# Will this change to a Trainium2 kernel pass its check?

The kernel runs 3 model parts in a row (aimv2, helium, llama1b) on the 8 cores of one Trainium2 chip. It is written with Tile and Bass and kept as a source tree under src/, which a build step joins into one file. The check builds it, runs it in the instruction-level simulator with the race detector on, and compares the outputs with a reference. The source before the change passes.

## The change

~~~diff
--- a/src/common/arena.py
+++ b/src/common/arena.py
@@ -18,7 +18,7 @@
 assert RECEIVE_END <= SLAB
 AIMV2 = SimpleNamespace(
     rows=(0, 1, 2, 3), q=4, k=5, v=6, table=7,
-    scores=(0, 1, 2, 3), weights=(4, 7), mix=(5, 6), project=(7, 1, 2, 3),
+    scores=(0, 1, 2, 3), weights=(4, 7), mix=(5, 6), project=(3, 1, 2, 3),
     gate=(4, 4, 6, 4), up=(5, 5, 7, 5), hidden=(0, 1), third=(4, 4, 6, 4), down=((6, 7), (2, 3), (2, 3), (2, 3)),
     fold=(2, 6, 2, 2), out=(2, 3, 3, 3),
 )
--- a/src/common/gains.py
+++ b/src/common/gains.py
@@ -1,21 +1,19 @@
 from src.common import arena
-from src.common.arena import wide
 from src.common.types import BF16, P
 RAW = {
     "entry": ("aimv2_g_a", 2, 4),
     "first": ("aimv2_g_m", 8, 1),
     "second": ("helium_g_a", 2, 8),
-    "third": ("llama1b_g_a", 8, 2),
+    "third": ("llama1b_g_a", 1, 16),
 }
 GROUPS = (("entry", "first"), ("second", "third"))
 class Gains:
     def __init__(self, arena_, at, end):
         self.raw = {}
-        self.raw["entry"], early = self.place(arena_, "entry", arena.HIDDEN1, arena.HIDDEN1_END)
-        self.raw["second"], _ = self.place(arena_, "second", early, arena.HIDDEN1_END)
-        for name in ("first", "third"):
-            self.raw[name], at = self.place(arena_, name, at, end)
-        self.end = at
+        self.raw["entry"], self.end = self.place(arena_, "entry", at, end)
+        at = arena.HIDDEN1
+        for name in ("first", "second", "third"):
+            self.raw[name], at = self.place(arena_, name, at, arena.HIDDEN1_END)
     def place(self, arena_, name, at, end):
         _, rows, step = RAW[name]
         return arena_.place(f"gain_{name}", [rows, step * P], BF16, at, end)
@@ -26,17 +24,18 @@
 def turn(k, number, which):
     nc, bank, columns, ident = k.nc, k.bank[number], getattr(k.consts, f"gains{which}"), k.consts.ident
     k.take(k.pe, number)
-    at = 0
+    at, total = 0, columns.shape[1]
     for name in GROUPS[which - 1]:
         _, rows, step = RAW[name]
         raw = k.gains.raw[name]
         steps = raw[:].rearrange("a (p b) -> a b p", b=step)
         for b in range(step):
-            inst = nc.tensor.transpose(wide(bank)[:, at : at + rows], steps[:, b, :], ident[0:rows, 0:rows])
+            one = dict(start=at == 0, stop=at + rows == total)
+            inst = nc.tensor.matmul(bank[:, at : at + rows], steps[:, b, :], ident[0:rows, 0:rows], **one)
             at += rows
     mark = k.pe.add(inst)
     k.pe.over(*(k.gains.raw[name] for name in GROUPS[which - 1]))
     k.dve.wait(mark)
-    k.give(k.dve.add(nc.vector.tensor_copy(columns[:], wide(bank)[:, 0:at])), number, f"gains{which}")
+    k.give(k.dve.add(nc.vector.tensor_copy(columns[:], bank[:, 0:total])), number, f"gains{which}")
     k.dve.over(bank)
 
--- a/src/common/stream.py
+++ b/src/common/stream.py
@@ -4,7 +4,7 @@
         self.tc, self.nc = tc, tc.nc
         self.ring = [tc.alloc_semaphore(f"load{i}") for i in range(RING)]
         self.next = 0
-    def load(self, name, loads, queue="sync", after=()):
+    def load(self, name, loads, queue="sync", after=(), cap=None):
         done, count, engine = {}, {}, getattr(self.nc, queue)
         with self.tc.tile_critical(name=name, done=done):
             if after:
@@ -14,7 +14,7 @@
                 i = self.next % RING
                 self.next += 1
                 count[i] = count.get(i, 0) + 16
-                engine.dma_start(dst, src).then_inc(self.ring[i], 16)
+                engine.dma_start(dst, src, **({"max_dma_last_dim": cap} if cap else {})).then_inc(self.ring[i], 16)
                 done.setdefault((self.ring[i], count[i]), []).append(tensor[:])
 def pieces(tensor, dst, src, step):
     n = dst.shape[1]
--- a/src/helium/loads.py
+++ b/src/helium/loads.py
@@ -12,8 +12,9 @@
     loads = [(raw, raw[:], k.ins[name][:, :].rearrange("(t p) c -> p t c", p=P)) for raw, name in ((b.cosn, "helium_cos"), (b.sinn, "helium_sin"))]
     k.stream.load("load_angles", loads)
 def load_front(k, b, after):
-    low, high = rows(k, b, 0), rows(k, b, 1)
-    k.stream.load("load_helium", [*low, *high], after=after)
+    k.stream.load("load_helium", [*rows(k, b, 0), rows(k, b, 1)[0]], after=after)
+def load_upper(k, b, after):
+    k.stream.load("load_helium_up", rows(k, b, 1)[1:], after=after)
 def load_back(k, b, after):
     src = k.ins["helium_w_o"][:, :].rearrange("(k p) c -> p k c", p=P)
     k.stream.load("load_helium_o", pieces(b.wo, b.wo[:], src, 8), after=after)
--- a/src/helium/project.py
+++ b/src/helium/project.py
@@ -9,7 +9,6 @@
     by_tile = out.rearrange("p (i j) -> p j i", j=KT)
     for j in range(KT):
         inst = k.nc.tensor.matmul(by_tile[:, j, :], a.zR[t][:, j, :], b.own[:, rows], start=j == 0, stop=False)
-    k.pe.over(a.zR[t], b.own)
     return inst
 def parts(b, t, h, cols):
     mix = (b.mixa, b.mixb)[h][t]
@@ -19,7 +18,7 @@
     for j, number in enumerate(HALVES):
         inst = residual(k, a, b, t, k.bank[number][:, 0:P], slice(j * P // KT, (j + 1) * P // KT))
     k.pe.add(inst)
-    k.pe.over(*(k.bank[number] for number in HALVES))
+    k.pe.over(a.zR[t], b.own, *(k.bank[number] for number in HALVES))
 def run_second(k, b, t):
     for j, number in enumerate(HALVES):
         inst = matmul.accumulate(k.nc, k.bank[number][:, 0:P], parts(b, t, 0, slice(j * P, (j + 1) * P)), start=False, stop=False)
@@ -45,7 +44,7 @@
     for h in range(HEADS):
         inst = matmul.accumulate(nc, out, parts(b, t, h, slice(0, OUT)), start=False, stop=h == HEADS - 1)
     n = k.pe.add(inst)
-    k.pe.over(b.mixa[t], b.mixb[t], b.wo)
+    k.pe.over(b.mixa[t], b.mixb[t], b.wo, a.zR[t], b.own)
     k.act.wait(n)
     b.at["projected", t] = k.give(k.act.add(nc.scalar.copy(b.ys[t][:], out)), number)
     k.act.over(k.bank[number], b.ys[t])
--- a/src/helium/qkv.py
+++ b/src/helium/qkv.py
@@ -10,8 +10,8 @@
     received, z = z_tile(a, t)
     if part < 2:
         k.take(k.pe, RAW[t][part])
+    k.pe.wait(*(b.at.get(("added", min(part, 1), j)) for j in range(KT)))
     if part == 0:
-        k.pe.wait(*(b.at.get(("added", j)) for j in range(KT)))
         for h in range(HEADS):
             cols = slice(h * P, (h + 1) * P)
             inst = matmul.accumulate(nc, k.bank[first][:, cols], [(column(b.wqkv, j, h * P, P), z[:, j, :]) for j in range(KT)])
--- a/src/helium/weights.py
+++ b/src/helium/weights.py
@@ -1,31 +1,32 @@
 from src.common.types import ACT, ALU, P
-from src.helium.config import GAIN, HEADS, PAIR, TILES
+from src.helium.config import GAIN, HEADS, KT, PAIR, TILES
 Q = HEADS * P
 def column(w, j, c, n):
     m, u = divmod(j, PAIR)
     first, width = (0, Q) if c < Q else (c - c % P, P)
     at = PAIR * first + u * width + c - first
     return w[:, m, at : at + n]
-def scale(k, b, lane, half, tiles):
+def scale(k, b, lane, half, part, tiles):
     tensor = (b.wqkv, b.wtwin)[half]
     k.take(lane, "gains2")
     for i in tiles:
         m, u = divmod(i, PAIR)
         gain = GAIN + 2 * i + half
         g = k.consts.gains2[:, gain : gain + 1]
-        for w in (column(tensor, i, 0, Q), tensor[:, m, PAIR * Q :].rearrange("p (s u c) -> p s u c", s=2, u=PAIR)[:, :, u, :]):
-            if lane is k.act:
-                n = lane.add(k.nc.scalar.activation(w, w, ACT.Copy, scale=g))
-            else:
-                n = lane.add(k.nc.vector.tensor_scalar(w, w, g, None, ALU.mult))
-        b.at["scaled", half, i] = n
+        w = tensor[:, m, PAIR * Q :].rearrange("p (s u c) -> p s u c", s=2, u=PAIR)[:, :, u, :] if part else column(tensor, i, 0, Q)
+        if lane is k.act:
+            n = lane.add(k.nc.scalar.activation(w, w, ACT.Copy, scale=g))
+        else:
+            n = lane.add(k.nc.vector.tensor_scalar(w, w, g, None, ALU.mult))
+        b.at["scaled", half, part, i] = n
     lane.over(tensor)
-def add_up(k, b, pairs):
-    for m in pairs:
-        k.dve.wait(*(b.at.get(("scaled", half, PAIR * m + u)) for half in range(2) for u in range(PAIR)))
-        n = k.dve.add(k.nc.vector.tensor_tensor(b.wqkv[:, m, :], b.wqkv[:, m, :], b.wtwin[:, m, :], ALU.add))
+def add_up(k, b, part):
+    cols = (slice(0, PAIR * Q), slice(PAIR * Q, 2 * PAIR * Q))[part]
+    for m in range(KT // PAIR):
+        k.dve.wait(*(b.at.get(("scaled", half, part, PAIR * m + u)) for half in range(2) for u in range(PAIR)))
+        n = k.dve.add(k.nc.vector.tensor_tensor(b.wqkv[:, m, cols], b.wqkv[:, m, cols], b.wtwin[:, m, cols], ALU.add))
         for u in range(PAIR):
-            b.at["added", PAIR * m + u] = n
+            b.at["added", part, PAIR * m + u] = n
     k.dve.over(b.wqkv, b.wtwin)
 def twice(k, b):
     for i, raw in enumerate((b.cosn, b.sinn)):
--- a/src/llama1b/enter.py
+++ b/src/llama1b/enter.py
@@ -1,6 +1,6 @@
 from src.common import consts, norms
 from src.common.arena import LLAMA1B
-from src.common.types import ALU, CORES, P
+from src.common.types import ALU, P
 from src.llama1b.config import EPS, GAIN, KT, SEQS, STAT
 BANK = LLAMA1B.chain
 def pick(k, b, c):
@@ -16,14 +16,13 @@
     k.give(k.act.add(nc.scalar.copy(c.xs[:], bank[:, 0 : 2 * SEQS].rearrange("p (j c) -> p j c", j=2))), BANK)
     k.act.over(bank, c.xs)
 def send(k, c):
-    k.exchange.gather(c.xR[:], c.xs[:], "R p j c -> S p R j c")
+    k.exchange.gather(c.xR[:], c.xs[:], "R (i v) j c -> S (R i) v j c", v=KT // 2)
 def gain(k, c):
-    columns = k.consts.gains2[:, GAIN : GAIN + KT].rearrange("p (j r) -> p r j", j=2).unsqueeze(3).to_broadcast([P, CORES, 2, SEQS])
-    out = c.xg[:].rearrange("p (r j) b -> p r j b", j=2)[:, :, :, 0:SEQS]
+    columns = k.consts.gains2[:, GAIN : GAIN + KT].unsqueeze(2).to_broadcast([P, KT, SEQS])
+    x, out = c.xR[:].rearrange("p v j c -> p (v j) c"), c.xg[:, :, 0:SEQS]
     k.take(k.dve, "llama tables")
-    c.at["gained"] = k.dve.add(k.nc.vector.tensor_tensor(out, c.xR[:], columns, ALU.mult))
+    c.at["gained"] = k.dve.add(k.nc.vector.tensor_tensor(out, x, columns, ALU.mult))
     k.dve.over(c.xg)
-    x = c.xR[:].rearrange("p r j c -> p (r j) c")
     c.at["squared"] = k.dve.add(k.nc.vector.tensor_tensor(c.sq[:], x, x, ALU.mult))
     k.dve.over(c.xR, c.sq)
 def sums(k, c):
--- a/src/llama1b/loads.py
+++ b/src/llama1b/loads.py
@@ -6,17 +6,16 @@
     n = SEQS // 2
     both = [(c.kc[i], c.kc[i][:], src[:, i * n : (i + 1) * n]) for i in range(2)] if which == "k" else pieces(c.vc, c.vc[:], src, n)
     k.stream.load("load_cache", [both[i] for i in halves], after=after)
-def pairs(ap):
-    return ap.rearrange("(r p j) c -> p r (j c)", p=P, j=2)
+def together(ap):
+    return ap.rearrange("(p u) c -> p u c", p=P)
 def load_queries(k, c, after):
-    k.stream.load("load_llama1b", [(c.wq, c.wq[:].rearrange("p (r j) c -> p r (j c)", j=2), pairs(k.ins["llama1b_w_q"][:, :]))], after=after)
+    k.stream.load("load_llama1b", [(c.wq, c.wq[:], together(k.ins["llama1b_w_q"][:, :]))], after=after, cap=1024)
 def load_angles(k, c):
     raws = ((c.cosn, "cos"), (c.sinn, "sin"))
     k.stream.load("load_llama1b_a", [(raw, raw[:], k.ins[f"llama1b_{name}"][0:1, :].to_broadcast([P, 32])) for raw, name in raws])
 def load_front(k, c, after):
-    ins = k.ins
-    loads = [(c.wkv, c.wkv[:, :, i, :, :].rearrange("p r j c -> p r (j c)"), pairs(ins[f"llama1b_w_{name}"][:, :])) for i, name in enumerate("kv")]
-    k.stream.load("load_llama1b", loads, after=after)
+    loads = [(c.wkv, c.wkv[:, i, :, :], together(k.ins[f"llama1b_w_{name}"][:, :])) for i, name in enumerate("kv")]
+    k.stream.load("load_llama1b", loads, after=after, cap=512)
 def load_back(k, c, after):
     src = k.ins["llama1b_w_o"][:, :].rearrange("(k p) c -> p k c", p=P)
     k.stream.load("load_llama1b_o", pieces(c.wo, c.wo[:], src, 8), after=after)
--- a/src/llama1b/plan.py
+++ b/src/llama1b/plan.py
@@ -8,7 +8,7 @@
     "vc": ([P, SEQS, TILES, HEAD], BF16),
 }
 FRONT_A = {"wq": ([P, KT, HEADS * HEAD], BF16)}
-FRONT_B = {"wkv": ([P, CORES, 2, 2, HEAD], BF16)}
+FRONT_B = {"wkv": ([P, 2, KT, HEAD], BF16)}
 BACK = {"wo": ([P, KT, OUT], BF16)}
 EARLY = {
     "cosn": ([P, 32], BF16),
@@ -39,7 +39,7 @@
     "rsum": ([P, 3], F32),
     "rinv": ([P, 1], F32),
 }
-RECEIVE = {"xR": ([P, CORES, 2, SEQS], BF16), "mixR": ([P, CORES, 2, SEQS], BF16), "yN": ([SEQS, CORES, OUT], BF16)}
+RECEIVE = {"xR": ([P, KT // 2, 2, SEQS], BF16), "mixR": ([P, CORES, 2, SEQS], BF16), "yN": ([SEQS, CORES, OUT], BF16)}
 class Plan(Places):
     def __init__(self, arena_, work_at, receive_at):
         super().__init__(arena_, "l_")
--- a/src/llama1b/qkv.py
+++ b/src/llama1b/qkv.py
@@ -23,7 +23,7 @@
         k.take(k.pe, BANK)
         k.pe.wait(c.at["gained"])
     for first in range(part * KT // 2, (part + 1) * KT // 2, GROUPS):
-        for cols, weights in ((slice(0, q), lambda i: c.wq[:, i, :]), (slice(q, COLUMNS), lambda i: c.wkv[:, i // 2, :, i % 2, :])):
+        for cols, weights in ((slice(0, q), lambda i: c.wq[:, i, :]), (slice(q, COLUMNS), lambda i: c.wkv[:, :, i, :])):
             for g in range(GROUPS):
                 i, rows = first + g, slice(g * GROUP, (g + 1) * GROUP)
                 one = dict(start=i == g and cols.start == 0, stop=i >= KT - GROUPS and cols.start == q)
--- a/src/schedule.py
+++ b/src/schedule.py
@@ -58,7 +58,7 @@
     divide, weights = a_att.divide, a_att.weights
     project, send_x1 = a_project.run, a_project.send
     gain = lambda lane, w, tiles: (a_up.gains, a, lane, w, tiles)
-    scale = lambda lane, half, tiles: (h_weights.scale, b, lane, half, tiles)
+    scale = lambda lane, half, part, tiles: (h_weights.scale, b, lane, half, part, tiles)
     sq, up, sums, roots = a_up.squares, a_up.products, a_up.sums, a_up.roots
     halve, activate, multiply, turn, down, send_down = a_up.halve, a_up.activate, a_up.multiply, a_up.turn, a_down.run, a_down.send
     queries, keys, values = a_qkv.copy_queries, a_qkv.copy_keys, a_qkv.copy_values
@@ -71,17 +71,15 @@
         (divide, a, 2), (weights, a, 2), (warm, 6, 1), (copy, a, 2, act), (exponents, a, 0), (mix, a, 2), (send_mix, a, 2),
         (divide, a, 3), (weights, a, 3), (warm, 5, 2), (copy, a, 3, dve), (mix, a, 3),
         (gains.turn, 4, 2), (divide, a, 0), gain(dve, a.wg, range(1)), (warm, 4, 1),
-        (project, a, 1), (send_x1, a, 1), (send_mix, a, 3), (weights, a, 0), (copy, a, 0, act), gain(dve, a.wg, range(1, 5)), (warm, 4, 2), (mix, a, 0),
-        (project, a, 2), (send_x1, a, 2), (h_loads.load_front, b, [a.x1s[2]]), gain(dve, a.wg, range(5, 8)), gain(act, a.wu, range(4)), (warm, 4, 6),
+        (project, a, 1), (send_x1, a, 1), (h_loads.load_front, b, [a.x1s[1]]), (weights, a, 0), (copy, a, 0, act), gain(dve, a.wg, range(1, 5)), (warm, 4, 2), (mix, a, 0),
+        (project, a, 2), (send_x1, a, 2), gain(dve, a.wg, range(5, 8)), gain(act, a.wu, range(4)), (warm, 4, 6),
         (sq, a, 1, dve), gain(dve, a.wu, range(4, 8)),
         (up, a, 1, 0, range(4)), (sums, a, 1), (roots, a, 1), (up, a, 1, 0, range(4, 8)), (halve, a, 1), (activate, a, 1), (up, a, 1, 1), (multiply, a, 1),
-        (turn, a, 1), (down, a, 1, dve, act), (send_down, a, 1), (project, a, 3), (send_x1, a, 3), (send_mix, a, 0),
-        (sq, a, 2, dve), (up, a, 2, 0), (h_weights.twice, b), (sums, a, 2), (roots, a, 2), scale(dve, 0, range(3)), (halve, a, 2), (activate, a, 2),
-        (up, a, 2, 1), (sq, a, 3, act), scale(dve, 0, (3, 4)), (multiply, a, 2), (h_weights.angles, b, (4, 5)), (warm, 2, 3), (turn, a, 2),
-        scale(act, 1, range(4)), scale(dve, 0, (5, 6, 7)), (warm, 2, 1),
-        (a_fold.run, a, 1), (a_fold.send, a, 1), (h_loads.load_back, b, [a.ys[1]]), (project, a, 0), scale(dve, 1, (5, 6, 7)), (down, a, 2, act, act),
-        (send_down, a, 2), scale(act, 1, (4,)), (h_weights.add_up, b, (0, 1)), (up, a, 3, 0), (sums, a, 3), (roots, a, 3),
-        (h_weights.add_up, b, (3, 2)), (halve, a, 3), (activate, a, 3), (up, a, 3, 1), (send_x1, a, 0), (l_loads.load_queries, c, [a.ys[1]]), (multiply, a, 3), (warm, 7, 1),
+        (turn, a, 1), (down, a, 1, dve, act), (send_down, a, 1), (h_loads.load_upper, b, [a.dns[1]]),
+        (sq, a, 2, dve), (up, a, 2, 0), (h_weights.twice, b), (sums, a, 2), (roots, a, 2), scale(act, 1, 0, range(3)), scale(dve, 0, 0, range(3)), (halve, a, 2), (activate, a, 2),
+        (up, a, 2, 1), scale(dve, 0, 0, (3, 4)), (multiply, a, 2), (h_weights.angles, b, (4, 5)), (warm, 2, 2), (l_qkv.tables, c),
+        (a_fold.run, a, 1), (a_fold.send, a, 1), (turn, a, 2), scale(act, 1, 0, range(3, 8)), scale(dve, 0, 0, (5, 6, 7)), scale(dve, 0, 1, range(8)), (h_weights.add_up, b, 0),
+        (down, a, 2, act, act), (send_down, a, 2), (send_mix, a, 3), (send_mix, a, 0), scale(dve, 1, 1, range(8)), (h_weights.add_up, b, 1),
     ]
 def helium(k, a, b, c):
     act, dve = k.act, k.dve
@@ -91,33 +89,31 @@
     swap, values, table, rotate = h_qkv.swap, h_qkv.values, h_norm.table, h_qkv.rotate
     mix = lambda t, h: [(h_att.mix, b, t, h), (h_att.send, b, t, h)]
     return [
-        (sq, a, b, 0, act),
+        (sq, a, b, 0, act), (h_loads.load_back, b, [a.zR[0]]), (l_loads.load_front, c, [a.zR[0]]),
         (products, a, b, 0, 0), (rounded, b, 0, 0), (sums, b, 0), (roots, b, 0), (products, a, b, 0, 1), (swap, b, 0, 0),
         (products, a, b, 0, 2), (rounded, b, 0, 1), (rotate, b, 0, 0), (swap, b, 0, 1), (values, b, 0), (spread, b, 0), (table, b, 0), (rotate, b, 0, 1),
-        (warm, 4, 3),
-        (scores, b, 0, 0), (scores, b, 0, 1), (exponents, b, 0, 0), (exponents, b, 0, 1), (warm, 5, 5),
-        (divide, b, 0, 0), (divide, b, 0, 1), (weights, b, 0, 0, dve), (weights, b, 0, 1, act), (warm, 5, 1), *mix(0, 0), *mix(0, 1), (fold, a, 2), (send_z, a, 2), (turn, a, 3),
-        (down, a, 3, dve, act), (a_up.squares, a, 0, act), (up, a, 0, 0), (a_up.sums, a, 0), (a_up.roots, a, 0), (a_up.halve, a, 0), (a_up.activate, a, 0),
-        (up, a, 0, 1), (send_down, a, 3), (a_up.multiply, a, 0), (a_fold.all_rows, a, 1, act, 3),
+        (a_project.run, a, 3), (a_project.send, a, 3),
+        (scores, b, 0, 0), (scores, b, 0, 1), (exponents, b, 0, 0), (exponents, b, 0, 1), (fold, a, 2), (warm, 5, 2), (a_up.squares, a, 3, act),
+        (divide, b, 0, 0), (divide, b, 0, 1), (weights, b, 0, 0, dve), (weights, b, 0, 1, act), (warm, 5, 1), *mix(0, 0), *mix(0, 1), (send_z, a, 2), (l_loads.load_queries, c, [b.mixa[0]]),
+        (up, a, 3, 0), (a_up.sums, a, 3), (a_up.roots, a, 3), (a_up.halve, a, 3), (a_up.activate, a, 3), (up, a, 3, 1), (a_up.multiply, a, 3), (a_fold.all_rows, a, 1, act, 3),
         (h_project.run, a, b, 0),
-        (sq, a, b, 1, dve), (l_enter.pick, b, c), (l_enter.send, c), (l_loads.load_front, c, [c.xs]), (l_loads.load_cache, c, "k", [0, 1], [c.xs]), (products, a, b, 1, 0), (rounded, b, 1, 0), (sums, b, 1), (roots, b, 1),
+        (sq, a, b, 1, dve), (l_enter.pick, b, c), (l_enter.send, c), (l_loads.load_cache, c, "k", [0, 1], [c.xs]),
+        (turn, a, 3), (down, a, 3, dve, act), (send_down, a, 3), (products, a, b, 1, 0), (rounded, b, 1, 0), (sums, b, 1), (roots, b, 1),
         (products, a, b, 1, 1), (swap, b, 1, 0), (products, a, b, 1, 2), (rounded, b, 1, 1), (rotate, b, 1, 0), (swap, b, 1, 1), (values, b, 1),
-        (spread, b, 1), (table, b, 1), (rotate, b, 1, 1), (fold, a, 3), (send_z, a, 3),
-        (scores, b, 1, 0), (scores, b, 1, 1), (turn, a, 0), (l_qkv.tables, c),
-        (l_enter.gain, c), (l_loads.load_cache, c, "v", [0, 1], [c.xR]), (l_loads.load_back, c, [c.xR]), (exponents, b, 1, 0), (exponents, b, 1, 1),
+        (spread, b, 1), (table, b, 1), (rotate, b, 1, 1), (a_project.run, a, 0), (a_project.send, a, 0),
+        (scores, b, 1, 0), (scores, b, 1, 1), (exponents, b, 1, 0), (exponents, b, 1, 1), (a_up.squares, a, 0, act),
+        (l_enter.gain, c), (l_loads.load_cache, c, "v", [0, 1], [c.xR]), (l_loads.load_back, c, [c.xR]),
         (l_qkv.products, c, 0), (l_enter.sums, c), (l_enter.roots, c), (l_qkv.scale_tables, c), (divide, b, 1, 0), (divide, b, 1, 1),
-        (l_qkv.products, c, 1), (l_qkv.rotate, c), (weights, b, 1, 0, act), (weights, b, 1, 1, act), keys[0], keys[1], keys[2], *mix(1, 0), *mix(1, 1),
-        (l_scores.spread, c), keys[3], (l_scores.scores, c), (l_scores.exponents, c),
-        (sq, a, b, 2, dve), (products, a, b, 2, 0), (rounded, b, 2, 0), (products, a, b, 2, 1), (sums, b, 2), (roots, b, 2), (l_scores.divide, c),
-        (swap, b, 2, 0), (products, a, b, 2, 2), (l_mix.turn, c), (rounded, b, 2, 1), (rotate, b, 2, 0), (values, b, 2), (spread, b, 2), (swap, b, 2, 1), (table, b, 2),
-        (rotate, b, 2, 1),
-        (h_project.send, b, 0), (outputs.store_y0, a, 1), (outputs.store_y1, b, 0), (l_mix.values, c), (scores, b, 2, 0), (scores, b, 2, 1), (l_mix.lift, c), (l_mix.send, c), (exponents, b, 2, 0),
-        (down, a, 0, act, act), (a_fold.turn_rows, a, 2, 1), (send_down, a, 0), (exponents, b, 2, 1), (divide, b, 2, 0),
-        (weights, b, 2, 0, act), (divide, b, 2, 1), (a_fold.copy_rows, a, 2, dve, 1), *mix(2, 0), (weights, b, 2, 1, dve),
-        (warm, 2, 1), *mix(2, 1), (warm, 2, 1),
-        (h_project.run, a, b, 1), (h_project.send, b, 1), (outputs.store_y0, a, 2),
-        (l_project.run, b, c), (outputs.send_y2, c), (fold, a, 0), (h_project.run_first, a, b, 2), (h_project.run_second, b, 2), (a_fold.rows, a, 0), (a_fold.send_rows, a, 0),
-        (h_project.run_half, b, 2, 0), (h_project.send_half, b, 0), (h_project.run_half, b, 2, 1), (h_project.send_half, b, 1),
+        (l_qkv.products, c, 1), (l_qkv.rotate, c), (weights, b, 1, 0, act), (weights, b, 1, 1, act), (fold, a, 3), (send_z, a, 3), *mix(1, 0), *mix(1, 1),
+        keys[0], keys[1], (l_scores.spread, c), keys[2], keys[3], (l_scores.scores, c), (l_scores.exponents, c),
+        (up, a, 0, 0), (a_up.sums, a, 0), (a_up.roots, a, 0), (l_scores.divide, c), (a_up.halve, a, 0), (a_up.activate, a, 0), (up, a, 0, 1), (l_mix.turn, c),
+        (sq, a, b, 2, dve), (products, a, b, 2, 0), (rounded, b, 2, 0), (l_mix.values, c), (a_up.multiply, a, 0), (products, a, b, 2, 1), (sums, b, 2), (roots, b, 2),
+        (swap, b, 2, 0), (l_mix.lift, c), (l_mix.send, c), (products, a, b, 2, 2), (rounded, b, 2, 1), (rotate, b, 2, 0), (values, b, 2), (spread, b, 2), (swap, b, 2, 1), (table, b, 2),
+        (rotate, b, 2, 1), (turn, a, 0), (h_project.send, b, 0), (outputs.store_y0, a, 1), (outputs.store_y1, b, 0),
+        (scores, b, 2, 0), (scores, b, 2, 1), (exponents, b, 2, 0), (down, a, 0, act, act), (send_down, a, 0), (exponents, b, 2, 1), (divide, b, 2, 0), (divide, b, 2, 1),
+        (h_project.run, a, b, 1), (weights, b, 2, 0, act), (weights, b, 2, 1, dve), *mix(2, 0), *mix(2, 1), (h_project.send, b, 1),
+        (a_fold.all_rows, a, 2, dve, 1), (outputs.store_y0, a, 2), (l_project.run, b, c), (outputs.send_y2, c), (fold, a, 0), (a_fold.rows, a, 0), (a_fold.send_rows, a, 0),
+        (h_project.run_first, a, b, 2), (h_project.run_second, b, 2), (h_project.run_half, b, 2, 0), (h_project.send_half, b, 0), (h_project.run_half, b, 2, 1), (h_project.send_half, b, 1),
         (a_fold.all_rows, a, 3, dve, 0), (outputs.close,), (outputs.store_last, a, b, c),
     ]
 
~~~

## Review

The diff moves gain tiles to HIDDEN1 in src/common/gains.py and changes the AIMV2.project banks in src/common/arena.py. Which byte ranges and banks does the arena file set, and how does place check them?

~~~text
$ cat -n src/common/arena.py | sed -n '1,80p'
1	from types import SimpleNamespace
2	from src.common.types import BF16, F32, P
3	SLAB = 207 * 1024
4	BANKS = 8
5	K = 1024
6	ENTRY, ENTRY_KEYS, ENTRY_END = 0, 16 * K, 24 * K
7	WEIGHTS1, WEIGHTS1_END = 24 * K, 49 * K
8	WORK1, WORK1_END = 49 * K, 88 * K
9	SOFTMAX1 = WORK1
10	HEADS1 = WORK1 + 8 * K
11	HIDDEN1, HIDDEN1_END = WORK1 + 12 * K, WORK1 + 12 * K + 7040
12	DOWN1 = WORK1_END - 11 * K
13	WEIGHTS2, WEIGHTS2_END = 88 * K, 112 * K
14	TWIN2, TWIN2_END = WEIGHTS2 + 8 * K, WEIGHTS2 + 16 * K
15	WORK2, WORK2_END = 112 * K, 132 * K
16	CONSTS, CONSTS_END = 132 * K, 136 * K
17	RECEIVE, RECEIVE_END = 136 * K, 206 * K
18	assert RECEIVE_END <= SLAB
19	AIMV2 = SimpleNamespace(
20	    rows=(0, 1, 2, 3), q=4, k=5, v=6, table=7,
21	    scores=(0, 1, 2, 3), weights=(4, 7), mix=(5, 6), project=(7, 1, 2, 3),
22	    gate=(4, 4, 6, 4), up=(5, 5, 7, 5), hidden=(0, 1), third=(4, 4, 6, 4), down=((6, 7), (2, 3), (2, 3), (2, 3)),
23	    fold=(2, 6, 2, 2), out=(2, 3, 3, 3),
24	)
25	HELIUM = SimpleNamespace(
26	    norm=(1, 0), raw=((6, 7), (6, 7), (4, 5)), swapped=(4, 5, 7), scores=((6, 7), (6, 7), (4, 5)), weights=(0, 1), project=(2, 5), halves=(7, 6),
27	)
28	LLAMA1B = SimpleNamespace(chain=3, qkv=2, past=2, values=2, keys=(6, 4, 5, 2))
29	class Arena:
30	    def __init__(self, nc, stack):
31	        self.nc = nc
32	        self.slab = stack.enter_context(nc.sbuf_tensor("slab", [P, SLAB // 2], BF16))
33	        self.base = nc.sbuf_base - SLAB
34	        self.bank = [stack.enter_context(nc.psum_tensor(f"bank{i}", [P, 512], F32)) for i in range(BANKS)]
35	        self.used = {}
36	    def place(self, name, shape, dtype, at, end=SLAB):
37	        size = 2 if dtype == BF16 else 4
38	        for n in shape[1:]:
39	            size *= n
40	        assert at % 64 == 0 and at + size <= end, (name, at, size, end)
41	        tensor = self.nc.alloc_sbuf_tensor_at(name, list(shape), dtype, offset=self.base + at)
42	        self.used[name] = (at, at + size)
43	        return tensor, -(-(at + size) // 64) * 64
44	    def lay(self, places, at, end, prefix=""):
45	        out = {}
46	        for name, (shape, dtype) in places.items():
47	            out[name], at = self.place(prefix + name, shape, dtype, at, end)
48	        return out, at
49	def wide(bank):
50	    return bank.bitcast(BF16)
~~~

The arena puts HIDDEN1 at 61 K to 61 K plus 7040 and WEIGHTS2 at 88 K; place checks that the start is a multiple of 64 and that the tile fits before the end. The diff puts gains first, second and third at HIDDEN1. Which aimv2 tiles lie there?

~~~text
$ cat -n src/aimv2/plan.py | sed -n '1,80p'
1	from src.aimv2.config import HIDDEN, KT, PARTS, STEP, TILES, TOKENS
2	from src.common import arena
3	from src.common.places import Places, per
4	from src.common.types import BF16, CORES, F32, P
5	ENTRY = {
6	    **per(TILES, "x", [P, KT * P], BF16),
7	    **per(2, "junk", [P, KT * P], BF16),
8	    "diag": ([P, 2, TILES, P], BF16),
9	    "table": ([P, TOKENS], F32),
10	}
11	TURNED = {"hT": ([P, KT, TOKENS], BF16)}
12	SQUARES = per(TILES, "sq", [P, KT, P], BF16)
13	WEIGHTS = {
14	    **per(PARTS, "w1", [P, 2, STEP, P], BF16),
15	    "w1v": ([P, KT, P], BF16),
16	    "wo": ([P, KT, P], BF16),
17	    "wg": ([P, KT, HIDDEN], BF16),
18	    "wu": ([P, KT, HIDDEN], BF16),
19	    "wd": ([P, 3, KT * P], BF16),
20	}
21	SOFTMAX = {**per(TILES, "P", [P, TOKENS], BF16), **per(TILES, "PT", [P, TILES, P], BF16)}
22	HEADS = {
23	    "qT": ([P, TOKENS], BF16),
24	    "kT": ([P, TOKENS], BF16),
25	    "v": ([P, TILES, P], BF16),
26	}
27	ROWS = {
28	    **per(2, "tanh", [P, HIDDEN], F32),
29	    **per(2, "gate", [P, HIDDEN], F32),
30	    **per(2, "hid", [P, HIDDEN], BF16),
31	}
32	WORK = {
33	    "xs": ([P, TILES, P], BF16),
34	    **per(TILES, "mixs", [P, P], BF16),
35	    **per(TILES, "x1f", [P, P], F32),
36	    **per(TILES, "x1s", [P, P], BF16),
37	    **per(TILES, "ys", [P, P], BF16),
38	    **per(TILES, "yn", [P, P], BF16),
39	    "ssq": ([P, TILES], F32),
40	    "r": ([P, TILES], F32),
41	    "high": ([P, TILES], BF16),
42	    "low": ([P, TILES], F32),
43	    **per(TILES, "nmax", [P, 1], F32),
44	    **per(TILES, "rsum", [P, 1], F32),
45	    **per(TILES, "rinv", [P, 1], F32),
46	    **per(TILES, "mean", [P, 1], F32),
47	    **per(TILES, "rh", [P, 1], F32),
48	    **per(TILES, "c", [P, 1], F32),
49	}
50	DOWN = {**per(TILES, "dns", [P, KT, P], BF16), **per(TILES, "hidT", [P, 3, P], BF16)}
51	RECEIVE = {
52	    **per(TILES, "mixR", [P, CORES, P], BF16),
53	    **per(TILES, "x1R", [P, CORES, P], BF16),
54	    **per(TILES, "dnR", [P, CORES, P], BF16),
55	    **per(TILES - 1, "zR", [P, CORES, P], BF16),
56	    **per(TILES, "yN", [P, CORES, P], BF16),
57	}
58	class Plan(Places):
59	    def __init__(self, arena_):
60	        super().__init__(arena_, "a_")
61	        self.at = {}
62	        self.lay(ENTRY, arena.ENTRY, arena.ENTRY_KEYS)
63	        self.lay(TURNED, arena.ENTRY_KEYS, arena.ENTRY_END)
64	        self.lay(SQUARES, arena.ENTRY_KEYS, arena.ENTRY_END)
65	        self.lay(WEIGHTS, arena.WEIGHTS1, arena.WEIGHTS1_END)
66	        self.lay(SOFTMAX, arena.SOFTMAX1, arena.HEADS1)
67	        self.lay(HEADS, arena.HEADS1, arena.HIDDEN1)
68	        self.lay(ROWS, arena.HIDDEN1, arena.HIDDEN1_END)
69	        self.lay(WORK, arena.HIDDEN1_END, arena.DOWN1)
70	        self.lay(DOWN, arena.DOWN1, arena.WORK1_END)
71	        self.receive_end = self.receive(RECEIVE, arena.RECEIVE, arena.RECEIVE_END)
~~~

The plan puts ROWS (tanh, gate, hid) at HIDDEN1, and SOFTMAX, HEADS, WORK elsewhere, so of these aimv2 groups only ROWS shares the new gain bytes. The changed turn uses take, over and wait, and the changed load fills a done dict. Where are these and the Stream, Gains and Lane classes defined?

~~~text
$ grep -rnE '^class |def (over|take|give|wait|add|turn|receive|gather|lay|free)|Gains\(|gains|Stream\(|WORK2|WEIGHTS2|TWIN2' src
src/aimv2/norm.py:5:def turn(k, p, t):
src/aimv2/config.py:11:def turn_of(t):
src/aimv2/plan.py:58:class Plan(Places):
src/aimv2/fold.py:17:def turn_rows(k, p, t, number):
src/aimv2/mlp_up.py:6:def gains(k, p, lane, w, tiles):
src/aimv2/mlp_up.py:8:        g = k.consts.gains1[:, GAIN_M + i : GAIN_M + i + 1]
src/aimv2/mlp_up.py:59:def turn(k, p, t):
src/aimv2/loads.py:2:from src.common import gains
src/aimv2/loads.py:10:    k.stream.load("load_gains", [gains.load(k, "entry"), gains.load(k, "first")], queue="scalar")
src/aimv2/loads.py:22:        gains.load(k, "second"), gains.load(k, "third"),
src/aimv2/qkv.py:8:    return k.consts.gains1[:, column : column + 1]
src/aimv2/qkv.py:9:def gains_qk(k, p):
src/aimv2/qkv.py:15:def gains_v(k, p):
src/schedule.py:12:from src.common import arena, consts, exchange, gains
src/schedule.py:37:        k.gains = gains.Gains(k.arena, k.consts.end, arena.CONSTS_END)
src/schedule.py:51:        (gains.turn, 7, 1), (warm, 7, 1), CUT,
src/schedule.py:60:    gain = lambda lane, w, tiles: (a_up.gains, a, lane, w, tiles)
src/schedule.py:66:        (a_qkv.gains_qk, a), (a_qkv.gains_v, a), (a_norm.diagonals, a), (a_qkv.products_qk, a),
src/schedule.py:73:        (gains.turn, 4, 2), (divide, a, 0), gain(dve, a.wg, range(1)), (warm, 4, 1),
src/common/arena.py:13:WEIGHTS2, WEIGHTS2_END = 88 * K, 112 * K
src/common/arena.py:14:TWIN2, TWIN2_END = WEIGHTS2 + 8 * K, WEIGHTS2 + 16 * K
src/common/arena.py:15:WORK2, WORK2_END = 112 * K, 132 * K
src/common/arena.py:29:class Arena:
src/common/arena.py:44:    def lay(self, places, at, end, prefix=""):
src/common/gains.py:11:class Gains:
src/common/gains.py:24:    raw = k.gains.raw[name]
src/common/gains.py:26:def turn(k, number, which):
src/common/gains.py:27:    nc, bank, columns, ident = k.nc, k.bank[number], getattr(k.consts, f"gains{which}"), k.consts.ident
src/common/gains.py:32:        raw = k.gains.raw[name]
src/common/gains.py:38:    k.pe.over(*(k.gains.raw[name] for name in GROUPS[which - 1]))
src/common/gains.py:40:    k.give(k.dve.add(nc.vector.tensor_copy(columns[:], wide(bank)[:, 0:at])), number, f"gains{which}")
src/common/core.py:5:class Core(Lanes):
src/common/core.py:12:        self.stream = Stream(tc)
src/common/core.py:15:    def take(self, lane, *names):
src/common/core.py:21:    def wait_for(self, lane, *names):
src/common/core.py:24:    def give(self, mark, *names):
src/common/stream.py:2:class Stream:
src/common/lanes.py:4:class Mark:
src/common/lanes.py:14:class Lane:
src/common/lanes.py:20:    def add(self, inst):
(68 lines in all)
~~~

The grep named the definitions: Lane in src/common/lanes.py, take and give in src/common/core.py. The schedule hunk reorders many steps, so the order in the unchanged parts matters. What does src/schedule.py list around the changed hunks?

~~~text
$ cat -n src/schedule.py | sed -n '16,92p'
16	from src.helium import attention as h_att
17	from src.helium import loads as h_loads
18	from src.helium import norm as h_norm
19	from src.helium import plan as h_plan
20	from src.helium import project as h_project
21	from src.helium import qkv as h_qkv
22	from src.helium import weights as h_weights
23	from src.llama1b import cache as l_cache
24	from src.llama1b import enter as l_enter
25	from src.llama1b import loads as l_loads
26	from src.llama1b import mix as l_mix
27	from src.llama1b import plan as l_plan
28	from src.llama1b import project as l_project
29	from src.llama1b import qkv as l_qkv
30	from src.llama1b import scores as l_scores
31	def run(tc, ins, outs):
32	    with ExitStack() as stack:
33	        k = Core(tc, ins, outs, stack)
34	        a = a_plan.Plan(k.arena)
35	        b = h_plan.Plan(k.arena, a.receive_end)
36	        c = l_plan.Plan(k.arena, b.work_end, b.receive_end)
37	        k.gains = gains.Gains(k.arena, k.consts.end, arena.CONSTS_END)
38	        with exchange.opened(tc, a.received + b.received + c.received, 32) as k.exchange, tc.manual_schedule():
39	            play(k, "enter", enter(k, a, b, c))
40	            play(k, "aimv2", aimv2(k, a, b, c))
41	            play(k, "helium", helium(k, a, b, c))
42	def enter(k, a, b, c):
43	    dve = k.dve
44	    turn, copy, squares = a_norm.turn, a_norm.copy, a_norm.squares
45	    return [
46	        (a_loads.load_entry, a),
47	        (consts.first,), (warm, 7, 3), CUT,
48	        (consts.rest,), (h_weights.constants, b), CUT,
49	        (a_loads.load_mlp, a), (a_loads.load_own, a), (h_project.load_own, b), (h_loads.load_angles, b), (l_loads.load_angles, c),
50	        (warm, 7, 4), (turn, a, 0), (copy, a, 0, dve), (squares, a, 0), (warm, 7, 3), CUT,
51	        (gains.turn, 7, 1), (warm, 7, 1), CUT,
52	        (turn, a, 1), (copy, a, 1, dve), (squares, a, 1), (turn, a, 2), (copy, a, 2, dve), (squares, a, 2), (warm, 7, 1),
53	        (turn, a, 3), (copy, a, 3, dve), (squares, a, 3), (warm, 7, 4), (a_norm.roots, a),
54	    ]
55	def aimv2(k, a, b, c):
56	    act, dve = k.act, k.dve
57	    scores, exponents, copy, mix, send_mix = a_att.scores, a_att.exponents, a_att.copy, a_att.mix, a_att.send
58	    divide, weights = a_att.divide, a_att.weights
59	    project, send_x1 = a_project.run, a_project.send
60	    gain = lambda lane, w, tiles: (a_up.gains, a, lane, w, tiles)
61	    scale = lambda lane, half, tiles: (h_weights.scale, b, lane, half, tiles)
62	    sq, up, sums, roots = a_up.squares, a_up.products, a_up.sums, a_up.roots
63	    halve, activate, multiply, turn, down, send_down = a_up.halve, a_up.activate, a_up.multiply, a_up.turn, a_down.run, a_down.send
64	    queries, keys, values = a_qkv.copy_queries, a_qkv.copy_keys, a_qkv.copy_values
65	    return [
66	        (a_qkv.gains_qk, a), (a_qkv.gains_v, a), (a_norm.diagonals, a), (a_qkv.products_qk, a),
67	        (a_qkv.products_v, a, range(6)), (queries, a, 1, 1), (keys, a), (queries, a, 2, 2),
68	        (scores, a, 1), (a_qkv.products_v, a, (6, 7)), (scores, a, 2), (scores, a, 3), (exponents, a, 1), (values, a),
69	        (queries, a, 0, 1), (scores, a, 0), (exponents, a, 2),
70	        (warm, 4, 2), (divide, a, 1), (weights, a, 1), (exponents, a, 3), (warm, 5, 2), (copy, a, 1, dve), (mix, a, 1), (send_mix, a, 1),
71	        (divide, a, 2), (weights, a, 2), (warm, 6, 1), (copy, a, 2, act), (exponents, a, 0), (mix, a, 2), (send_mix, a, 2),
72	        (divide, a, 3), (weights, a, 3), (warm, 5, 2), (copy, a, 3, dve), (mix, a, 3),
73	        (gains.turn, 4, 2), (divide, a, 0), gain(dve, a.wg, range(1)), (warm, 4, 1),
74	        (project, a, 1), (send_x1, a, 1), (send_mix, a, 3), (weights, a, 0), (copy, a, 0, act), gain(dve, a.wg, range(1, 5)), (warm, 4, 2), (mix, a, 0),
75	        (project, a, 2), (send_x1, a, 2), (h_loads.load_front, b, [a.x1s[2]]), gain(dve, a.wg, range(5, 8)), gain(act, a.wu, range(4)), (warm, 4, 6),
76	        (sq, a, 1, dve), gain(dve, a.wu, range(4, 8)),
77	        (up, a, 1, 0, range(4)), (sums, a, 1), (roots, a, 1), (up, a, 1, 0, range(4, 8)), (halve, a, 1), (activate, a, 1), (up, a, 1, 1), (multiply, a, 1),
78	        (turn, a, 1), (down, a, 1, dve, act), (send_down, a, 1), (project, a, 3), (send_x1, a, 3), (send_mix, a, 0),
79	        (sq, a, 2, dve), (up, a, 2, 0), (h_weights.twice, b), (sums, a, 2), (roots, a, 2), scale(dve, 0, range(3)), (halve, a, 2), (activate, a, 2),
80	        (up, a, 2, 1), (sq, a, 3, act), scale(dve, 0, (3, 4)), (multiply, a, 2), (h_weights.angles, b, (4, 5)), (warm, 2, 3), (turn, a, 2),
81	        scale(act, 1, range(4)), scale(dve, 0, (5, 6, 7)), (warm, 2, 1),
82	        (a_fold.run, a, 1), (a_fold.send, a, 1), (h_loads.load_back, b, [a.ys[1]]), (project, a, 0), scale(dve, 1, (5, 6, 7)), (down, a, 2, act, act),
83	        (send_down, a, 2), scale(act, 1, (4,)), (h_weights.add_up, b, (0, 1)), (up, a, 3, 0), (sums, a, 3), (roots, a, 3),
84	        (h_weights.add_up, b, (3, 2)), (halve, a, 3), (activate, a, 3), (up, a, 3, 1), (send_x1, a, 0), (l_loads.load_queries, c, [a.ys[1]]), (multiply, a, 3), (warm, 7, 1),
85	    ]
86	def helium(k, a, b, c):
87	    act, dve = k.act, k.dve
88	    scores, exponents, divide, weights, keys = h_att.scores, h_att.exponents, h_att.divide, h_att.weights, l_cache.steps(k, c)
89	    up, turn, down, send_down, fold, send_z = a_up.products, a_up.turn, a_down.run, a_down.send, a_fold.run, a_fold.send
90	    sq, products, sums, roots, rounded, spread = h_norm.squares, h_qkv.products, h_norm.sums, h_norm.roots, h_qkv.rounded, h_norm.spread
91	    swap, values, table, rotate = h_qkv.swap, h_qkv.values, h_norm.table, h_qkv.rotate
92	    mix = lambda t, h: [(h_att.mix, b, t, h), (h_att.send, b, t, h)]
~~~

The same grep named src/common/lanes.py for Lane and Mark. The diff moves calls to over, wait and add in several files. How do add, over and wait make order, and what does over release to the scheduler?

~~~text
$ cat -n src/common/lanes.py | sed -n '1,75p'
1	from contextlib import contextmanager
2	from dataclasses import dataclass
3	@dataclass(frozen=True)
4	class Mark:
5	    lane: "Lane"
6	    section: int
7	    n: int
8	def flat(marks):
9	    for m in marks:
10	        if isinstance(m, tuple):
11	            yield from flat(m)
12	        elif m is not None:
13	            yield m
14	class Lane:
15	    def __init__(self, tc, engine, name):
16	        self.engine, self.sem = engine, tc.alloc_semaphore(name)
17	        self.n, self.section, self.done = 0, 0, None
18	    def begin(self, section, done):
19	        self.n, self.section, self.done = 0, section, done
20	    def add(self, inst):
21	        inst.then_inc(self.sem, 1)
22	        self.n += 1
23	        return Mark(self, self.section, self.n)
24	    def wait(self, *marks):
25	        last = {}
26	        for m in flat(marks):
27	            if m.section == self.section and m.n > last.get(m.lane.sem.num, m).n - 1:
28	                last[m.lane.sem.num] = m
29	        for m in last.values():
30	            self.engine.wait_ge(m.lane.sem, m.n)
31	    def over(self, *tensors):
32	        self.done.setdefault((self.sem, self.n), []).extend(t[:] for t in tensors)
33	class Lanes:
34	    def __init__(self, tc):
35	        nc = tc.nc
36	        self.tc, self.sections = tc, 0
37	        self.touched = {}
38	        self.pe = Lane(tc, nc.tensor, "pe")
39	        self.act = Lane(tc, nc.scalar, "act")
40	        self.dve = Lane(tc, nc.vector, "dve")
41	        self.pool = Lane(tc, nc.gpsimd, "pool")
42	        self.all = (self.pe, self.act, self.dve, self.pool)
43	    @contextmanager
44	    def section(self, name):
45	        self.sections += 1
46	        self.touched.clear()
47	        done = {}
48	        for lane in self.all:
49	            lane.begin(self.sections, done)
50	        with self.tc.tile_critical(name=name, done=done):
51	            yield
52	            for lane in self.all:
53	                if lane.n:
54	                    lane.over(*self.touched.values())
~~~

Lane waits hold only inside a section, and over hands tiles to the scheduler at the current count. Aimv2 and helium are each played from one list with loads and sends in it. What do take and give guard in src/common/core.py?

~~~text
$ cat -n src/common/core.py | sed -n '1,70p'
1	from src.common.arena import Arena
2	from src.common.consts import Consts
3	from src.common.lanes import Lanes
4	from src.common.stream import Stream
5	class Core(Lanes):
6	    def __init__(self, tc, ins, outs, stack):
7	        super().__init__(tc)
8	        self.nc, self.ins, self.outs = tc.nc, ins, outs
9	        self.arena = Arena(tc.nc, stack)
10	        self.bank = self.arena.bank
11	        self.consts = Consts(self.arena, self.touched)
12	        self.stream = Stream(tc)
13	        self.exchange = None
14	        self.held, self.busy = {}, set()
15	    def take(self, lane, *names):
16	        self.wait_for(lane, *names)
17	        for name in names:
18	            if isinstance(name, int):
19	                assert name not in self.busy, f"bank {name} is still in use"
20	                self.busy.add(name)
21	    def wait_for(self, lane, *names):
22	        assert not self.busy & set(names), f"of banks {names} one is still in use"
23	        lane.wait(*(self.held.get(name) for name in names))
24	    def give(self, mark, *names):
25	        for name in names:
26	            self.held[name] = mark
27	            self.busy.discard(name)
28	        return mark
~~~

Core.py defines take and give for banks and for other names; the placement of llama1b tiles is still unknown, and the diff changes wkv, xR and the schedule of load_queries and load_front. Which byte ranges do wq, wkv, wo and the caches take in src/llama1b/plan.py?

~~~text
$ cat -n src/llama1b/plan.py | sed -n '1,70p'
1	from src.common import arena
2	from src.common.places import Places, per
3	from src.common.types import BF16, CORES, F32, P
4	from src.llama1b.config import GROUP, HEAD, HEADS, KT, OUT, PAIRS, PAST, QUARTERS, ROWS, SEQS, TILES
5	CACHE = {
6	    **per(2, "kc", [P, SEQS // 2, TILES, HEAD], BF16),
7	    "keysT": ([P, PAIRS, PAST], BF16),
8	    "vc": ([P, SEQS, TILES, HEAD], BF16),
9	}
10	FRONT_A = {"wq": ([P, KT, HEADS * HEAD], BF16)}
11	FRONT_B = {"wkv": ([P, CORES, 2, 2, HEAD], BF16)}
12	BACK = {"wo": ([P, KT, OUT], BF16)}
13	EARLY = {
14	    "cosn": ([P, 32], BF16),
15	    "sinn": ([P, 32], BF16),
16	    "xs": ([P, 2, SEQS], BF16),
17	    "ownT": ([SEQS, QUARTERS, P], BF16),
18	    "mixq": ([P, QUARTERS, HEAD], BF16),
19	    "trigr": ([P, 2, 2, 32], F32),
20	}
21	TURN_A = {"turnA": ([P, HEADS + 1, HEAD], F32), "vnew": ([SEQS, HEAD], BF16)}
22	TURN_B = {"turnB": ([P, HEADS + 1, HEAD], F32), "knew": ([P, SEQS], BF16)}
23	TURNED = {"turned": ([P, HEADS + 1, HEAD], BF16)}
24	SPREAD = {
25	    "spread": ([P, PAIRS * GROUP], BF16),
26	    "trig": ([P, 2, 2, 32], F32),
27	    "vparts": ([P, HEAD], BF16),
28	}
29	TAIL = {
30	    "sq": ([P, KT, SEQS], BF16),
31	    "xg": ([P, KT, GROUP], BF16),
32	    "weights": ([P, PAST + SEQS], BF16),
33	    "weightsT": ([P, TILES, ROWS], BF16),
34	    "mixs": ([P, 2, SEQS], BF16),
35	    "ys": ([SEQS, OUT], BF16),
36	    "mean": ([P, 1], F32),
37	    "r": ([P, 1], F32),
38	    "nmax": ([P, 3], F32),
39	    "rsum": ([P, 3], F32),
40	    "rinv": ([P, 1], F32),
41	}
42	RECEIVE = {"xR": ([P, CORES, 2, SEQS], BF16), "mixR": ([P, CORES, 2, SEQS], BF16), "yN": ([SEQS, CORES, OUT], BF16)}
43	class Plan(Places):
44	    def __init__(self, arena_, work_at, receive_at):
45	        super().__init__(arena_, "l_")
46	        self.at = {}
47	        self.lay(CACHE, arena.ENTRY, arena.ENTRY_END)
48	        self.lay(FRONT_A, arena.TWIN2, arena.TWIN2_END)
49	        self.lay(SPREAD, self.lay(FRONT_B, arena.WEIGHTS1, arena.WEIGHTS1 + 4 * arena.K), arena.WEIGHTS1 + 6 * arena.K)
50	        self.lay(BACK, arena.RECEIVE, arena.RECEIVE + 8 * arena.K)
51	        self.lay(EARLY, work_at, arena.WORK2_END)
52	        rows = arena.HIDDEN1
53	        self.lay(TURN_A, rows, rows + 1408)
54	        self.lay(TURN_B, rows + 2 * 1408, rows + 3 * 1408)
55	        self.lay(TURNED, rows + 4 * 1408, rows + 4 * 1408 + 704)
56	        self.lay(TAIL, self.receive(RECEIVE, receive_at, arena.RECEIVE_END), arena.SLAB)
~~~

CACHE is laid from arena.ENTRY to ENTRY_END and a.sq at ENTRY_KEYS, while the new list puts load_cache v between squares(a, 0) and sums(a, 0). Which tile does squares write and sums read in src/aimv2/mlp_up.py, and on which engines?

~~~text
$ cat -n src/aimv2/mlp_up.py | sed -n '1,78p'
1	from src.aimv2.config import EPS, GAIN_M, HID, HIDDEN, KT, STAT, turn_of
2	from src.common import norms
3	from src.common.arena import AIMV2, wide
4	from src.common.types import ACT, ALU, P
5	GATE, UP, TURN = AIMV2.gate, AIMV2.up, AIMV2.hidden
6	def gains(k, p, lane, w, tiles):
7	    for i in tiles:
8	        g = k.consts.gains1[:, GAIN_M + i : GAIN_M + i + 1]
9	        if lane is k.act:
10	            n = lane.add(k.nc.scalar.activation(w[:, i, :], w[:, i, :], ACT.Copy, scale=g))
11	        else:
12	            n = lane.add(lane.engine.tensor_scalar(w[:, i, :], w[:, i, :], g, None, ALU.mult))
13	        p.at["gained", id(w), i] = n
14	    lane.over(w)
15	def squares(k, p, t, lane):
16	    p.at["squared", t] = norms.square(k, lane, p.sq[t][:], p.x1R[t][:])
17	    lane.over(p.x1R[t], p.sq[t])
18	def products(k, p, t, part, tiles=range(KT)):
19	    nc, (number, w) = k.nc, ((GATE[t], p.wg), (UP[t], p.wu))[part]
20	    bank = k.bank[number]
21	    if tiles[0] == 0:
22	        k.take(k.pe, number)
23	    for j in tiles:
24	        k.pe.wait(p.at.get(("gained", id(w), j)))
25	        inst = nc.tensor.matmul(bank[:, 0:HIDDEN], p.x1R[t][:, j, :], w[:, j, :], start=j == 0, stop=j == KT - 1)
26	    p.at["multiplied", t, part] = k.pe.add(inst)
27	    k.pe.over(p.x1R[t], w, bank)
28	def sums(k, p, t):
29	    p.at["summed", t] = norms.sums(k, TURN[turn_of(t) % 2], p.sq[t], STAT, p.at["squared", t])
30	def roots(k, p, t):
31	    p.at["rooted", t] = norms.root(k, TURN[turn_of(t) % 2], p.mean[t], p.rh[t], 4 * EPS, p.at["summed", t])
32	def halve(k, p, t):
33	    k.dve.wait(p.at["rooted", t])
34	    p.at["halved", t] = k.dve.add(k.nc.vector.scalar_tensor_tensor(p.c[t][:], p.rh[t][:], 2.0, p.rh[t][:], ALU.mult, ALU.mult))
35	    k.dve.over(p.rh[t], p.c[t])
36	def activate(k, p, t):
37	    nc, i = k.nc, turn_of(t) % 2
38	    gate = k.bank[GATE[t]]
39	    k.take(k.act, ("tanh", i))
40	    k.act.wait(p.at["multiplied", t, 0], p.at["rooted", t])
41	    n = k.act.add(nc.scalar.activation(p.tanh[i][:], gate[:, 0:HIDDEN], ACT.Tanh, scale=p.rh[t][:]))
42	    k.act.over(p.rh[t])
43	    k.take(k.dve, ("gate", i))
44	    k.dve.wait(n)
45	    n = k.dve.add(nc.vector.scalar_tensor_tensor(p.gate[i][:], p.tanh[i][:], 1.0, gate[:, 0:HIDDEN], ALU.add, ALU.mult))
46	    p.at["gated", t] = k.give(n, GATE[t], ("tanh", i))
47	    k.dve.over(gate, p.tanh[i], p.gate[i])
48	def multiply(k, p, t):
49	    nc, i = k.nc, turn_of(t) % 2
50	    up = k.bank[UP[t]]
51	    k.take(k.dve, ("hid", i))
52	    k.dve.wait(p.at["multiplied", t, 1], p.at["gated", t], p.at["halved", t])
53	    for j, (first, w) in enumerate(HID):
54	        cols = slice(first, first + w)
55	        n = k.dve.add(nc.vector.scalar_tensor_tensor(p.hid[i][:, cols], up[:, cols], p.c[t][:], p.gate[i][:, cols], ALU.mult, ALU.mult))
56	        p.at["hidden", t, j] = n
57	    k.give(n, UP[t], ("gate", i))
58	    k.dve.over(up, p.gate[i], p.c[t], p.hid[i])
59	def turn(k, p, t):
60	    nc, i = k.nc, turn_of(t) % 2
61	    for j, (first, w) in enumerate(HID):
62	        number = (TURN[i], TURN[1 - i], AIMV2.third[t])[j]
63	        out = wide(k.bank[number])[0:w, 0:P]
64	        k.take(k.pe, number)
65	        k.pe.wait(p.at["hidden", t, j])
66	        n = k.pe.add(nc.tensor.transpose(out, p.hid[i][:, first : first + w], k.consts.ident[:]))
67	        k.act.wait(n)
68	        p.at["turned", t, j] = k.give(k.act.add(nc.scalar.copy(p.hidT[t][0:w, j, :], out)), number)
69	        k.act.over(k.bank[number], p.hidT[t])
70	    k.give(n, ("hid", i))
71	    k.pe.over(p.hid[i])
~~~

In src/aimv2/mlp_up.py squares writes sq[t] on the lane given, sums passes sq[t] to norms.sums, so sq[0] must live across load_cache v if the bytes overlap. What sizes SEQS, TILES, PAIRS and KT, who uses CUT and play, and where do the helium tiles and CONSTS lie?

~~~text
$ grep -rnE '^(SEQS|TILES|PAIRS|PAST|KT|HEAD|HEADS|HIDDEN|P|CORES|TOKENS|GROUP|OUT|CUT|ROWS)\b.*=|CUT|def play|self\.lay\(|\.lay\(|\.sq\b|\bkeysT|"gains[12]"|def turn_of|\.vc\b' src
src/aimv2/config.py:1:TOKENS, WIDTH, HEAD, HIDDEN = 512, 1024, 128, 352
src/aimv2/config.py:2:TILES = TOKENS // 128
src/aimv2/config.py:4:KT = WIDTH // 128
src/aimv2/config.py:11:def turn_of(t):
src/aimv2/plan.py:22:HEADS = {
src/aimv2/plan.py:27:ROWS = {
src/aimv2/plan.py:62:        self.lay(ENTRY, arena.ENTRY, arena.ENTRY_KEYS)
src/aimv2/plan.py:63:        self.lay(TURNED, arena.ENTRY_KEYS, arena.ENTRY_END)
src/aimv2/plan.py:64:        self.lay(SQUARES, arena.ENTRY_KEYS, arena.ENTRY_END)
src/aimv2/plan.py:65:        self.lay(WEIGHTS, arena.WEIGHTS1, arena.WEIGHTS1_END)
src/aimv2/plan.py:66:        self.lay(SOFTMAX, arena.SOFTMAX1, arena.HEADS1)
src/aimv2/plan.py:67:        self.lay(HEADS, arena.HEADS1, arena.HIDDEN1)
src/aimv2/plan.py:68:        self.lay(ROWS, arena.HIDDEN1, arena.HIDDEN1_END)
src/aimv2/plan.py:69:        self.lay(WORK, arena.HIDDEN1_END, arena.DOWN1)
src/aimv2/plan.py:70:        self.lay(DOWN, arena.DOWN1, arena.WORK1_END)
src/aimv2/mlp_up.py:16:    p.at["squared", t] = norms.square(k, lane, p.sq[t][:], p.x1R[t][:])
src/aimv2/mlp_up.py:17:    lane.over(p.x1R[t], p.sq[t])
src/aimv2/mlp_up.py:29:    p.at["summed", t] = norms.sums(k, TURN[turn_of(t) % 2], p.sq[t], STAT, p.at["squared", t])
src/outputs.py:14:    early = a.mixR + a.x1R + a.dnR + a.zR + b.mixa + b.mixb + b.yN[:1] + [c.xR, c.mixR, *c.kc, c.vc, c.wo, c.wq, c.wkv, b.wo]
src/schedule.py:14:from src.common.play import CUT, play
src/schedule.py:47:        (consts.first,), (warm, 7, 3), CUT,
src/schedule.py:48:        (consts.rest,), (h_weights.constants, b), CUT,
src/schedule.py:50:        (warm, 7, 4), (turn, a, 0), (copy, a, 0, dve), (squares, a, 0), (warm, 7, 3), CUT,
src/schedule.py:51:        (gains.turn, 7, 1), (warm, 7, 1), CUT,
src/common/consts.py:19:    "gains1": ([P, 16], F32),
src/common/consts.py:20:    "gains2": ([P, 32], F32),
src/common/consts.py:24:        self.tensors, self.end = arena_.lay(PLACES, arena.CONSTS, arena.CONSTS_END)
src/common/places.py:7:        tensors, at = self.arena.lay(places, at, end, self.prefix)
src/common/places.py:16:        at = self.lay(places, at, end)
src/common/types.py:8:P = 128
src/common/types.py:9:CORES = 8
src/common/play.py:1:CUT = "cut"
src/common/play.py:3:def play(k, name, steps):
src/common/play.py:14:        if step == CUT:
src/llama1b/mix.py:37:            inst = nc.tensor.matmul(mix[32 * q : 32 * q + HEADS, block(g)], weights, c.vc[:, b, t, :], start=False, stop=last)
src/llama1b/mix.py:39:    pe.over(c.vnew, c.ownT, c.weightsT, c.vc)
src/llama1b/config.py:1:SEQS, WIDTH, HEAD, HEADS, PAST = 16, 2048, 64, 4, 512
src/llama1b/config.py:2:KT = 16
src/llama1b/config.py:3:TILES = PAST // 128
src/llama1b/config.py:4:PAIRS = SEQS // 2
(75 lines in all)
~~~

SEQS 16, TILES 4, HEAD 64, PAIRS 8, PAST 512: kc take 2 times 4096, keysT 8192, so vc starts at 16384 with 8192 bytes, over all of a.sq. The helium places did not show. How does src/common/play.py split a list at loads?

~~~text
$ cat -n src/common/play.py | sed -n '1,50p'
1	CUT = "cut"
2	OUTSIDE = ("send", "store", "load", "close")
3	def play(k, name, steps):
4	    inside, count = [], 0
5	    def flush():
6	        nonlocal count
7	        if inside:
8	            with k.section(f"{name}{count}"):
9	                for fn, *args in inside:
10	                    fn(k, *args)
11	            inside.clear()
12	            count += 1
13	    for step in steps:
14	        if step == CUT:
15	            flush()
16	        elif step[0].__name__.split("__")[-1].startswith(OUTSIDE):
17	            flush()
18	            step[0](k, *step[1:])
19	        else:
20	            inside.append(step)
21	    flush()
~~~

In src/common/play.py a load step flushes the open section, so load_cache v falls between the section writing a.sq[0] and the one reading it. How does the library treat a read of a tensor whose bytes a later tensor at the same address has written?

~~~text
$ grep -rnE '(stale|overwrit|uninitiali[sz]ed|unwritten|another tensor|different tensor|overlapping|clobber)' lib/concourse
(library or docs, not printed)
~~~

The library lines that came back did not show how such a read is treated. What do the docs say of overlapping alloc_sbuf_tensor_at tensors?

~~~text
$ grep -rnE '(sbuf_tensor_at|manual_schedule|overlap.*(tile|tensor|address|byte)|same (bytes|address|memory)|after (its )?release|released (tile|slot)|deadlock|tile_critical)' docs
(library or docs, not printed)
~~~

By 02-tile.md, for critical sections with done=, tensors that alloc_sbuf_tensor_at puts on common bytes under differing names count as aliases (not one whose SBTensorHandle the kernel builds itself), and Tile orders their accesses at the edges of such a section and outside its body as it would overlapping ones to a single tensor; the lines found did not show how the simulator treats a read of bytes that another tensor wrote. Open: the helium tile placement, room for the 1024-byte entry gain behind the constants, and the body of exchange.gather. Does the check fail on the read of a.sq[0] after load_cache v?

## Verdict

1. The change moves gains, splits the helium weight load, changes the llama1b layouts and reorders src/schedule.py. 2. Deciding bytes: src/llama1b/plan.py:5-9 and 47 lay kc (2 x 4096), keysT (8192) and vc (8192) from ENTRY, so vc is 16384 to 24576. src/aimv2/plan.py:12 and 64 lay sq[0] to sq[3] from ENTRY_KEYS, 16384, at 2048 bytes each; vc covers sq[0]. 3. The old helium list runs squares, products and sums of tile 0 before load_cache v. 4. The new list runs squares(a, 0), then load_cache v, and sums(a, 0) later. src/common/play.py:16-18 flushes at a load, so the write of sq[0] precedes the vc load and norms.sums gets sq[0] in a later section. The mark "squared" of src/aimv2/mlp_up.py:29 is from an earlier section and adds no wait (lanes.py:27). 5. If Tile keeps the written order of these aliases at the section edges, the read likely waits for the vc load and finds vc data: no race, but bytes of another tensor. Wrong or NaN values would be the consequence. 6. Gains at HIDDEN1 take 256 + 2048 + 4096 = 6400 of 7040 bytes. Tile 0 likely uses the second tanh, gate and hid buffers, away from turnA and turnB. 7. Open, weighed lower: entry gain room, helium placement, the gather pattern.

Forecast: bad read.

## The check

~~~text
tile_stack_aimv2_helium_llama1b.py: 45 modules, 1735 lines
E   concourse.bass_interp.WorkerFailure: Worker process crashed during simulation: 1 (exit code 1), 2 (exit code 1), 3 (exit code 1), 4 (exit code 1), 5 (exit code 1), 6 (exit code 1), 7 (exit code 1), 8 (exit code 1)
E   Worker 1 raised RuntimeError: Attempt to read data for sbuf tensor timed_kernel/a_sq0_118 (id: 31) accessed memory that's potentially conflicting with
E     - timed_kernel/l_vc_307 (debug: Some(OpDebugInfo(OpDebugInfoData { op_name: None, tensorizer_id: None, filename: Some("tile_stack_aimv2_helium_llama1b.py"), lineno: Some(56), bass_funcname: Some("common_arena__Arena.place"), kernel_name: Some("test_tile_stack_aimv2_helium_llama1b:timed_kernel"), 
E    [len(self.mem_ids) = 255]
E   caused by RuntimeError: in instruction I-2069: OpDebugInfo(OpDebugInfoData { op_name: None, tensorizer_id: None, filename: Some("tile_stack_aimv2_helium_llama1b.py"), lineno: Some(303), bass_funcname: Some("common_matmul__accumulate"), kernel_name: Some("test_tile_stack_aimv2_helium_llama1b:timed_kernel"), 
E   (The other workers' errors are in this exception's `raised`, and on stderr.)
1 failed
~~~

## Finding the cause

The run stopped on the read of a_sq0 that conflicts with l_vc, in common_matmul accumulate, as the layout gave. The V load has to come after sums(a, 0). On which lines of the changed tree do load_cache and sums of tile 0 stand?

~~~text
$ grep -rnE 'load_cache|a_up\.sums, a, 0|l_mix\.values, c|def values|def divide|def exponents|def scores|def sums|def root' src
src/aimv2/norm.py:26:def roots(k, p):
src/aimv2/attention.py:5:def scores(k, p, t):
src/aimv2/attention.py:12:def exponents(k, p, t):
src/aimv2/attention.py:15:def divide(k, p, t):
src/aimv2/mlp_up.py:28:def sums(k, p, t):
src/aimv2/mlp_up.py:30:def roots(k, p, t):
src/schedule.py:100:        (sq, a, b, 1, dve), (l_enter.pick, b, c), (l_enter.send, c), (l_loads.load_cache, c, "k", [0, 1], [c.xs]),
src/schedule.py:105:        (l_enter.gain, c), (l_loads.load_cache, c, "v", [0, 1], [c.xR]), (l_loads.load_back, c, [c.xR]),
src/schedule.py:109:        (up, a, 0, 0), (a_up.sums, a, 0), (a_up.roots, a, 0), (l_scores.divide, c), (a_up.halve, a, 0), (a_up.activate, a, 0), (up, a, 0, 1), (l_mix.turn, c),
src/schedule.py:110:        (sq, a, b, 2, dve), (products, a, b, 2, 0), (rounded, b, 2, 0), (l_mix.values, c), (a_up.multiply, a, 0), (products, a, b, 2, 1), (sums, b, 2), (roots, b, 2),
src/common/attention.py:4:def exponents(k, number, keys, nmax, weights, total, scored, scale=None):
src/common/attention.py:21:def divide(k, keys, weights, total, inverse, powered):
src/common/softmax.py:4:def exponents(nc, out, scores, negated, total, scale=1.0):
src/common/softmax.py:6:def divide(k, p, total, inverse):
src/common/norms.py:14:def sums(k, number, sq, stat, squared):
src/common/norms.py:21:def root(k, number, mean, r, eps, summed):
src/llama1b/mix.py:24:def values(k, c):
src/llama1b/enter.py:28:def sums(k, c):
src/llama1b/enter.py:35:def roots(k, c):
src/llama1b/scores.py:39:def scores(k, c):
src/llama1b/scores.py:56:def exponents(k, c):
src/llama1b/scores.py:70:def divide(k, c):
src/llama1b/loads.py:4:def load_cache(k, c, which, halves, after):
src/llama1b/loads.py:8:    k.stream.load("load_cache", [both[i] for i in halves], after=after)
src/helium/norm.py:11:def sums(k, b, t):
src/helium/norm.py:14:def roots(k, b, t):
src/helium/attention.py:7:def scores(k, b, t, h):
src/helium/attention.py:15:def exponents(k, b, t, h):
src/helium/attention.py:21:def divide(k, b, t, h):
src/helium/qkv.py:38:def values(k, b, t):
~~~

The V load is on src/schedule.py:105, sums(a, 0) and roots(a, 0) on 109, and l_mix.values on 110. Moving the load cuts the section there. Which tiles and banks do norms.sums and norms.root hand over?

~~~text
$ cat -n src/common/norms.py | sed -n '1,45p'
1	from src.common import matmul
2	from src.common.types import ACT, ALU
3	def square_rows(nc, junk, ssq, x, width):
4	    return nc.scalar.activation(junk, x, ACT.Square, scale=width**-0.5, accum_out=ssq)
5	def add_eps(engine, out, mean, eps):
6	    return engine.tensor_scalar(out, mean, eps, None, ALU.add)
7	def inverse_root(k, r, shifted):
8	    exponent = k.consts.exponent[0 : r.shape[0], 0 : r.shape[1]]
9	    return k.nc.gpsimd.tensor_tensor(r, shifted, exponent, ALU.pow)
10	def square(k, lane, sq, x):
11	    if lane is k.act:
12	        return lane.add(k.nc.scalar.activation(sq, x, ACT.Square))
13	    return lane.add(k.nc.vector.tensor_tensor(sq, x, x, ALU.mult))
14	def sums(k, number, sq, stat, squared):
15	    bank, column, rows = k.bank[number], k.consts.stat[:, stat : stat + 1], sq.shape[2]
16	    k.take(k.pe, number)
17	    k.pe.wait(squared)
18	    n = k.pe.add(matmul.accumulate(k.nc, bank[0:rows, 0:1], [(sq[:, j, :], column) for j in range(sq.shape[1])]))
19	    k.pe.over(sq, bank)
20	    return n
21	def root(k, number, mean, r, eps, summed):
22	    bank, rows = k.bank[number], mean.shape[0]
23	    k.dve.wait(summed)
24	    n = k.give(k.dve.add(add_eps(k.nc.vector, mean[:], bank[0:rows, 0:1], eps)), number)
25	    k.dve.over(bank)
26	    k.pool.wait(n)
27	    n = k.pool.add(inverse_root(k, r[:], mean[:]))
28	    k.pool.over(mean, r)
29	    return n
~~~

The llama1b softmax runs on both sides of the new section edge, with exponents before it and divide after it. Which tiles does src/llama1b/scores.py hand over?

~~~text
$ cat -n src/llama1b/scores.py | sed -n '1,80p'
1	from src.common import softmax
2	from src.common.arena import LLAMA1B
3	from src.common.types import ACT, ALU
4	from src.llama1b.config import GROUP, GROUPS, HEAD, HEADS, PAST, SCALE, SEQS
5	TURN, PASTS, NEW = LLAMA1B.chain, LLAMA1B.past, LLAMA1B.chain
6	V = (HEADS + 1) * SEQS
7	def spread(k, c):
8	    nc, pe, act, dve = k.nc, k.pe, k.act, k.dve
9	    bank, groups = k.bank[TURN], k.consts.groups
10	    k.take(pe, TURN)
11	    pe.wait(c.at["rotated"])
12	    out = bank[:, 0:V].rearrange("p (h b) -> p h b", h=HEADS + 1)
13	    for h in range(HEADS + 1):
14	        for s in range(2):
15	            nc.tensor.matmul(out[s * HEAD : (s + 1) * HEAD, h, :], c.turned[:, h, :], groups[:], start=h == 0, stop=h == HEADS)
16	    pe.wait(c.at["vparts"])
17	    n = pe.add(nc.tensor.matmul(bank[0:SEQS, V : V + HEAD], groups[:], c.vparts[:], start=True, stop=True))
18	    pe.over(c.turned, c.vparts)
19	    matrix = c.spread[:].rearrange("p (g x) -> p g x", g=GROUPS)
20	    done = []
21	    for s, lane in enumerate((act, dve)):
22	        lane.wait(n)
23	        k.take(lane, "llama tables")
24	        rows = slice(s * HEAD, (s + 1) * HEAD)
25	        for u in range(2):
26	            at = (GROUP + 8) * u + 4 * s
27	            dst, src = matrix[rows, :, at : at + HEADS], out[rows, 0:HEADS, 2 * u + s :: 4].rearrange("p h g -> p g h")
28	            if lane is act:
29	                lane.add(nc.scalar.activation(dst, src, ACT.Copy, scale=SCALE))
30	            else:
31	                lane.add(nc.vector.tensor_scalar(dst, src, SCALE, None, ALU.mult))
32	        copy = nc.scalar.copy if lane is act else nc.vector.tensor_copy
33	        done.append(lane.add(copy(c.knew[rows, :], out[rows, HEADS, :])))
34	        if lane is act:
35	            done.append(lane.add(copy(c.vnew[:], bank[0:SEQS, V : V + HEAD])))
36	            c.at["vnew"] = done[-1]
37	        lane.over(bank, c.spread, c.knew, c.vnew)
38	    c.at["spread"] = k.give(tuple(done), TURN)
39	def scores(k, c):
40	    nc, pe = k.nc, k.pe
41	    past, new, ident = k.bank[PASTS], k.bank[NEW], k.consts.ident
42	    rows = lambda g: slice(g * GROUP, (g + 1) * GROUP)
43	    stationary = lambda g, u: c.spread[:, (2 * g + u) * GROUP : (2 * g + u + 1) * GROUP]
44	    k.take(pe, PASTS, NEW)
45	    pe.wait(c.at["spread"], *(c.at[x] for x in c.at if x[0] == "keys"))
46	    for u in range(2):
47	        for g in range(GROUPS):
48	            inst = nc.tensor.matmul(past[rows(g), :], stationary(g, u), c.keysT[:, 2 * g + u, :], start=u == 0, stop=u == 1)
49	    c.at["scored"] = pe.add(inst)
50	    nc.tensor.matmul(new[:, 0:SEQS], ident[:], k.consts.own_key[:], start=True, stop=False)
51	    for u in range(2):
52	        for g in range(GROUPS):
53	            inst = nc.tensor.matmul(new[rows(g), 0:SEQS], stationary(g, u), c.knew[:], start=False, stop=u == 1)
54	    c.at["scored new"] = pe.add(inst)
55	    pe.over(c.spread, c.knew, c.keysT, past, new)
56	def exponents(k, c):
57	    nc, act, dve = k.nc, k.act, k.dve
58	    past, new = k.bank[PASTS], k.bank[NEW]
59	    dve.wait(c.at["scored"])
60	    dve.add(softmax.negated_max(nc, c.nmax[:, 0:1], past[:]))
61	    dve.wait(c.at["scored new"])
62	    n = dve.add(softmax.negated_max(nc, c.nmax[:, 1:2], new[:, 0:SEQS]))
63	    dve.wait(n)
64	    n = dve.add(nc.vector.tensor_tensor(c.nmax[:, 2:3], c.nmax[:, 0:1], c.nmax[:, 1:2], ALU.min))
65	    act.wait(n)
66	    act.add(softmax.exponents(nc, c.weights[:, 0:PAST], past[:], c.nmax[:, 2:3], c.rsum[:, 0:1]))
67	    n = act.add(softmax.exponents(nc, c.weights[:, PAST:], new[:, 0:SEQS], c.nmax[:, 2:3], c.rsum[:, 1:2]))
68	    c.at["powered"] = k.give(n, PASTS, NEW)
69	    act.over(past, new, c.nmax, c.weights, c.rsum)
70	def divide(k, c):
71	    nc, dve = k.nc, k.dve
72	    dve.wait(c.at["powered"])
73	    n = dve.add(nc.vector.tensor_tensor(c.rsum[:, 2:3], c.rsum[:, 0:1], c.rsum[:, 1:2], ALU.add))
74	    dve.wait(n)
75	    c.at["weighed"] = softmax.divide(k, c.weights[:], c.rsum[:, 2:3], c.rinv[:])
76	    dve.over(c.weights, c.rsum, c.rinv)
~~~

The same edge also sits between l_scores.spread and l_mix.values, which is the reader of c.vc found so far. What does src/llama1b/mix.py read and wait for in turn and values?

~~~text
$ cat -n src/llama1b/mix.py | sed -n '1,60p'
1	from src.common.arena import LLAMA1B, wide
2	from src.common.types import P
3	from src.llama1b.config import GROUPS, HEAD, HEADS, PAST, QUARTERS, SEQS, TILES
4	BANK, MIX = LLAMA1B.chain, LLAMA1B.values
5	def turn(k, c):
6	    nc, pe, dve = k.nc, k.pe, k.dve
7	    bank, ident = k.bank[BANK], k.consts.ident
8	    k.take(pe, BANK)
9	    pe.wait(c.at["weighed"])
10	    past = wide(bank)[:, 0 : TILES * P].rearrange("p (t g x) -> p t g x", t=TILES, g=GROUPS)
11	    own = wide(bank)[0:SEQS, TILES * P : (TILES + 1) * P].rearrange("b (g x) -> b g x", g=GROUPS)
12	    for t in range(TILES):
13	        nc.tensor.transpose(wide(bank)[:, t * P : (t + 1) * P], c.weights[:, t * P : (t + 1) * P], ident[:])
14	    n = pe.add(nc.tensor.transpose(wide(bank)[0:SEQS, TILES * P : (TILES + 1) * P], c.weights[:, PAST:], ident[:]))
15	    pe.over(c.weights)
16	    dve.wait(n)
17	    k.take(dve, "llama tables")
18	    blocks = c.ownT[:].rearrange("b g (q x) -> b g q x", q=4)[:, :, :, 0:HEADS]
19	    used = 4 * HEADS
20	    dve.add(nc.vector.tensor_copy(blocks, own[:, :, 0:used].rearrange("b g (q h) -> b g q h", q=4)))
21	    dst = c.weightsT[:].rearrange("p t (g x) -> p t g x", g=GROUPS)
22	    c.at["weights turned"] = k.give(dve.add(nc.vector.tensor_copy(dst, past[:, :, :, 0:used])), BANK)
23	    dve.over(bank, c.ownT, c.weightsT)
24	def values(k, c):
25	    nc, pe, act = k.nc, k.pe, k.act
26	    mix = k.bank[MIX]
27	    block = lambda g: slice(g * HEAD, (g + 1) * HEAD)
28	    k.take(pe, MIX)
29	    pe.wait(c.at["weights turned"], c.at["vnew"])
30	    for g in range(QUARTERS):
31	        nc.tensor.matmul(mix[:, block(g)], c.ownT[:, g, :], c.vnew[:], start=g == 0, stop=False)
32	    for b in range(SEQS):
33	        g, q = divmod(b, 4)
34	        for t in range(TILES):
35	            weights = c.weightsT[:, t, b * HEADS : (b + 1) * HEADS]
36	            last = g == QUARTERS - 1 and t == TILES - 1
37	            inst = nc.tensor.matmul(mix[32 * q : 32 * q + HEADS, block(g)], weights, c.vc[:, b, t, :], start=False, stop=last)
38	    n = pe.add(inst)
39	    pe.over(c.vnew, c.ownT, c.weightsT, c.vc)
40	    act.wait(n)
41	    src = mix[:, 0 : QUARTERS * HEAD].rearrange("p (g e) -> p g e", g=QUARTERS)
42	    c.at["mixed"] = k.give(act.add(nc.scalar.copy(c.mixq[:], src)), MIX)
43	    act.over(mix, c.mixq)
44	def lift(k, c):
45	    nc, pe, act = k.nc, k.pe, k.act
46	    bank = k.bank[BANK]
47	    k.take(pe, BANK)
48	    pe.wait(c.at["mixed"])
49	    out = bank[:, 0 : 2 * SEQS].rearrange("p (i g q) -> p i g q", i=2, g=QUARTERS)
50	    for s in range(2):
51	        for g in range(QUARTERS):
52	            dst = out[s * HEAD : (s + 1) * HEAD, :, g, :]
53	            inst = nc.tensor.matmul(dst, c.mixq[:, g, :], k.consts.select[:, s, :, :], start=g == 0, stop=g == QUARTERS - 1)
54	    n = pe.add(inst)
55	    pe.over(c.mixq)
56	    act.wait(n)
57	    k.give(act.add(nc.scalar.copy(c.mixs[:], bank[:, 0 : 2 * SEQS].rearrange("p (h b) -> p h b", h=2))), BANK)
58	    act.over(bank, c.mixs)
59	def send(k, c):
60	    k.exchange.gather(c.mixR[:], c.mixs[:], "R p h b -> S p R h b")
~~~

The load goes out through src/llama1b/loads.py and the stream, with an after list and a queue. What does load wait for?

~~~text
$ cat -n src/common/stream.py | sed -n '1,30p'
1	RING = 12
2	class Stream:
3	    def __init__(self, tc):
4	        self.tc, self.nc = tc, tc.nc
5	        self.ring = [tc.alloc_semaphore(f"load{i}") for i in range(RING)]
6	        self.next = 0
7	    def load(self, name, loads, queue="sync", after=(), cap=None):
8	        done, count, engine = {}, {}, getattr(self.nc, queue)
9	        with self.tc.tile_critical(name=name, done=done):
10	            if after:
11	                engine.keepalive_nop([engine.lower_ap(t[:]) for t in after])
12	                done[self.ring[self.next % RING], 16] = [t[:] for t in after]
13	            for tensor, dst, src in loads:
14	                i = self.next % RING
15	                self.next += 1
16	                count[i] = count.get(i, 0) + 16
17	                engine.dma_start(dst, src, **({"max_dma_last_dim": cap} if cap else {})).then_inc(self.ring[i], 16)
18	                done.setdefault((self.ring[i], count[i]), []).append(tensor[:])
19	def pieces(tensor, dst, src, step):
20	    n = dst.shape[1]
21	    return [(tensor, dst[:, i : min(i + step, n)], src[:, i : min(i + step, n)]) for i in range(0, n, step)]
~~~

Other readers of a.sq or of the cache bytes may stand in the changed list. How does the helium list read between lines 90 and 118?

~~~text
$ cat -n src/schedule.py | sed -n '84,119p'
84	def helium(k, a, b, c):
85	    act, dve = k.act, k.dve
86	    scores, exponents, divide, weights, keys = h_att.scores, h_att.exponents, h_att.divide, h_att.weights, l_cache.steps(k, c)
87	    up, turn, down, send_down, fold, send_z = a_up.products, a_up.turn, a_down.run, a_down.send, a_fold.run, a_fold.send
88	    sq, products, sums, roots, rounded, spread = h_norm.squares, h_qkv.products, h_norm.sums, h_norm.roots, h_qkv.rounded, h_norm.spread
89	    swap, values, table, rotate = h_qkv.swap, h_qkv.values, h_norm.table, h_qkv.rotate
90	    mix = lambda t, h: [(h_att.mix, b, t, h), (h_att.send, b, t, h)]
91	    return [
92	        (sq, a, b, 0, act), (h_loads.load_back, b, [a.zR[0]]), (l_loads.load_front, c, [a.zR[0]]),
93	        (products, a, b, 0, 0), (rounded, b, 0, 0), (sums, b, 0), (roots, b, 0), (products, a, b, 0, 1), (swap, b, 0, 0),
94	        (products, a, b, 0, 2), (rounded, b, 0, 1), (rotate, b, 0, 0), (swap, b, 0, 1), (values, b, 0), (spread, b, 0), (table, b, 0), (rotate, b, 0, 1),
95	        (a_project.run, a, 3), (a_project.send, a, 3),
96	        (scores, b, 0, 0), (scores, b, 0, 1), (exponents, b, 0, 0), (exponents, b, 0, 1), (fold, a, 2), (warm, 5, 2), (a_up.squares, a, 3, act),
97	        (divide, b, 0, 0), (divide, b, 0, 1), (weights, b, 0, 0, dve), (weights, b, 0, 1, act), (warm, 5, 1), *mix(0, 0), *mix(0, 1), (send_z, a, 2), (l_loads.load_queries, c, [b.mixa[0]]),
98	        (up, a, 3, 0), (a_up.sums, a, 3), (a_up.roots, a, 3), (a_up.halve, a, 3), (a_up.activate, a, 3), (up, a, 3, 1), (a_up.multiply, a, 3), (a_fold.all_rows, a, 1, act, 3),
99	        (h_project.run, a, b, 0),
100	        (sq, a, b, 1, dve), (l_enter.pick, b, c), (l_enter.send, c), (l_loads.load_cache, c, "k", [0, 1], [c.xs]),
101	        (turn, a, 3), (down, a, 3, dve, act), (send_down, a, 3), (products, a, b, 1, 0), (rounded, b, 1, 0), (sums, b, 1), (roots, b, 1),
102	        (products, a, b, 1, 1), (swap, b, 1, 0), (products, a, b, 1, 2), (rounded, b, 1, 1), (rotate, b, 1, 0), (swap, b, 1, 1), (values, b, 1),
103	        (spread, b, 1), (table, b, 1), (rotate, b, 1, 1), (a_project.run, a, 0), (a_project.send, a, 0),
104	        (scores, b, 1, 0), (scores, b, 1, 1), (exponents, b, 1, 0), (exponents, b, 1, 1), (a_up.squares, a, 0, act),
105	        (l_enter.gain, c), (l_loads.load_cache, c, "v", [0, 1], [c.xR]), (l_loads.load_back, c, [c.xR]),
106	        (l_qkv.products, c, 0), (l_enter.sums, c), (l_enter.roots, c), (l_qkv.scale_tables, c), (divide, b, 1, 0), (divide, b, 1, 1),
107	        (l_qkv.products, c, 1), (l_qkv.rotate, c), (weights, b, 1, 0, act), (weights, b, 1, 1, act), (fold, a, 3), (send_z, a, 3), *mix(1, 0), *mix(1, 1),
108	        keys[0], keys[1], (l_scores.spread, c), keys[2], keys[3], (l_scores.scores, c), (l_scores.exponents, c),
109	        (up, a, 0, 0), (a_up.sums, a, 0), (a_up.roots, a, 0), (l_scores.divide, c), (a_up.halve, a, 0), (a_up.activate, a, 0), (up, a, 0, 1), (l_mix.turn, c),
110	        (sq, a, b, 2, dve), (products, a, b, 2, 0), (rounded, b, 2, 0), (l_mix.values, c), (a_up.multiply, a, 0), (products, a, b, 2, 1), (sums, b, 2), (roots, b, 2),
111	        (swap, b, 2, 0), (l_mix.lift, c), (l_mix.send, c), (products, a, b, 2, 2), (rounded, b, 2, 1), (rotate, b, 2, 0), (values, b, 2), (spread, b, 2), (swap, b, 2, 1), (table, b, 2),
112	        (rotate, b, 2, 1), (turn, a, 0), (h_project.send, b, 0), (outputs.store_y0, a, 1), (outputs.store_y1, b, 0),
113	        (scores, b, 2, 0), (scores, b, 2, 1), (exponents, b, 2, 0), (down, a, 0, act, act), (send_down, a, 0), (exponents, b, 2, 1), (divide, b, 2, 0), (divide, b, 2, 1),
114	        (h_project.run, a, b, 1), (weights, b, 2, 0, act), (weights, b, 2, 1, dve), *mix(2, 0), *mix(2, 1), (h_project.send, b, 1),
115	        (a_fold.all_rows, a, 2, dve, 1), (outputs.store_y0, a, 2), (l_project.run, b, c), (outputs.send_y2, c), (fold, a, 0), (a_fold.rows, a, 0), (a_fold.send_rows, a, 0),
116	        (h_project.run_first, a, b, 2), (h_project.run_second, b, 2), (h_project.run_half, b, 2, 0), (h_project.send_half, b, 0), (h_project.run_half, b, 2, 1), (h_project.send_half, b, 1),
117	        (a_fold.all_rows, a, 3, dve, 0), (outputs.close,), (outputs.store_last, a, b, c),
118	    ]
~~~

Among what is handed over before the new edge are sq and bank in norms.sums, mean and rh in norms.root, and weights and rsum in exponents. The step l_mix.values on line 110 of src/schedule.py reads c.vc (src/llama1b/mix.py:37). Does the kernel pass with the V load between roots(a, 0) and l_scores.divide?

The message names a read of a_sq0 in matmul accumulate that conflicts with l_vc. The plan of aimv2 places sq[0] at 16384 with 2048 bytes; CACHE places vc after 2 x 4096 + 8192 = 16384, with 8192 bytes. In the changed src/schedule.py, squares(a, 0) writes sq[0] on line 104, load_cache "v" on line 105 flushes the section and overwrites those bytes, and sums(a, 0) on line 109 reads sq[0] through norms.sums. The schedule hunk set this off: it moved up and sums of tile 0 behind the V load, where the old list had sums before it. The load has only c.xR in its after list.

~~~diff
--- a/src/schedule.py
+++ b/src/schedule.py
@@ -102,11 +102,11 @@
         (products, a, b, 1, 1), (swap, b, 1, 0), (products, a, b, 1, 2), (rounded, b, 1, 1), (rotate, b, 1, 0), (swap, b, 1, 1), (values, b, 1),
         (spread, b, 1), (table, b, 1), (rotate, b, 1, 1), (a_project.run, a, 0), (a_project.send, a, 0),
         (scores, b, 1, 0), (scores, b, 1, 1), (exponents, b, 1, 0), (exponents, b, 1, 1), (a_up.squares, a, 0, act),
-        (l_enter.gain, c), (l_loads.load_cache, c, "v", [0, 1], [c.xR]), (l_loads.load_back, c, [c.xR]),
+        (l_enter.gain, c), (l_loads.load_back, c, [c.xR]),
         (l_qkv.products, c, 0), (l_enter.sums, c), (l_enter.roots, c), (l_qkv.scale_tables, c), (divide, b, 1, 0), (divide, b, 1, 1),
         (l_qkv.products, c, 1), (l_qkv.rotate, c), (weights, b, 1, 0, act), (weights, b, 1, 1, act), (fold, a, 3), (send_z, a, 3), *mix(1, 0), *mix(1, 1),
         keys[0], keys[1], (l_scores.spread, c), keys[2], keys[3], (l_scores.scores, c), (l_scores.exponents, c),
-        (up, a, 0, 0), (a_up.sums, a, 0), (a_up.roots, a, 0), (l_scores.divide, c), (a_up.halve, a, 0), (a_up.activate, a, 0), (up, a, 0, 1), (l_mix.turn, c),
+        (up, a, 0, 0), (a_up.sums, a, 0), (a_up.roots, a, 0), (l_loads.load_cache, c, "v", [0, 1], [c.xR]), (l_scores.divide, c), (a_up.halve, a, 0), (a_up.activate, a, 0), (up, a, 0, 1), (l_mix.turn, c),
         (sq, a, b, 2, dve), (products, a, b, 2, 0), (rounded, b, 2, 0), (l_mix.values, c), (a_up.multiply, a, 0), (products, a, b, 2, 1), (sums, b, 2), (roots, b, 2),
         (swap, b, 2, 0), (l_mix.lift, c), (l_mix.send, c), (products, a, b, 2, 2), (rounded, b, 2, 1), (rotate, b, 2, 0), (values, b, 2), (spread, b, 2), (swap, b, 2, 1), (table, b, 2),
         (rotate, b, 2, 1), (turn, a, 0), (h_project.send, b, 0), (outputs.store_y0, a, 1), (outputs.store_y1, b, 0),
~~~

The build likely accepts the new section edge, the read of a_sq0 should find its own bytes, and l_mix.values should read the V cache loaded before it. The check likely passes; the remaining risk is another shared place that the first stop hid.

~~~text
tile_stack_aimv2_helium_llama1b.py: 45 modules, 1735 lines
Relative error of output 0 in the simulator: 3.684e-03
Relative error of output 1 in the simulator: 6.046e-03
Relative error of output 2 in the simulator: 7.658e-03
1 passed
~~~

The fix was run again with one part left out at a time (lines of the changed kernel):
- src/schedule.py:105: needed; without it: E   concourse.bass_interp.WorkerFailure: Worker process crashed during simulation: 1 (exit code 1), 2 (exit code 1), 3 (exit code 1), 4 (exit code 1), 5 (exit code 1), 6 (exit code 1), 7 (exit code 1)
- src/schedule.py:109: needed; without it: E   concourse.bass_interp.WorkerFailure: Worker process crashed during simulation: 1 (exit code 1), 3 (exit code 1), 4 (exit code 1), 7 (exit code 1), 8 (exit code 1)

## Why

The aimv2 tile sq[0], laid by src/aimv2/plan.py, starts at byte 16384 of the slab and takes 2048 bytes; the llama1b tile vc, laid by src/llama1b/plan.py, starts at the same byte and takes 8192. The changed helium list in src/schedule.py placed load_cache "v" (line 105) after squares(a, 0) on line 104, which writes sq[0], and before sums(a, 0) on line 109, which reads it. The first run stopped at a read of a_sq0 that was potentially conflicting with l_vc, in common_matmul__accumulate. With that load moved behind roots(a, 0), and no other edit, the kernel passed.

In these runs the order that put the V load between the write and the read of sq[0] failed, while the order that put it after sums(a, 0) and before l_mix.values held.

Read before the verdict: src/common/arena.py:1-80, src/aimv2/plan.py:1-80, src/schedule.py:16-92, src/common/lanes.py:1-75, src/common/core.py:1-70, src/llama1b/plan.py:1-70, src/aimv2/mlp_up.py:1-78, src/common/play.py:1-50.
